# Will this change to a Trainium2 kernel pass its check?

The kernel runs 3 model parts in a row (cnx2, whispe, mpt1b) on the 8 cores of one Trainium2 chip. It is written with Tile and Bass and kept as a source tree under src/, which a build step joins into one file. The check builds it, runs it in the instruction-level simulator with the race detector on, and compares the outputs with a reference. The source before the change passes.

## The change

~~~diff
--- a/src/cnx2/down.py
+++ b/src/cnx2/down.py
@@ -1,13 +1,15 @@
 from src.cnx2.config import CHUNKS
 from src.common.partials import tile_sums
-def down(g, s, c, ready=None):
+def down(g, s, c, ready=None, only=None, ring="down1"):
     t, pe = g.t, g.lanes.pe
     for n, tile in enumerate(CHUNKS[c]):
+        if only is not None and n != only:
+            continue
         half, at = tile // 3, tile % 3 * 128
         hid = t["hid1" + "ab"[half]]
         if ready:
             pe.wait(*ready[half])
-        m = tile_sums(g, s, lambda k: hid[:, k, at:at + 128], t["wdn1"], g.rings["down1"], (t[f"yp1{c}"], n))
+        m = tile_sums(g, s, lambda k: hid[:, k, at:at + 128], t["wdn1"], g.rings[ring], (t[f"yp1{c}"], n))
         s.done(m, hid, t["wdn1"])
 def send(g, c):
     g.ex.scatter(g.t[f"yr1{c}"][:], g.t[f"yp1{c}"][:], "R (S i) t c -> S (R i) t c", sizes={"i": 16})
--- a/src/mpt1b/cache.py
+++ b/src/mpt1b/cache.py
@@ -1,11 +1,12 @@
 from src.common.consts import BF
 from src.mpt1b.config import PER
-def flip(g, s, c):
+def flip(g, s, c, ring="flip", dve_too=True):
     t, L, nc = g.t, g.lanes, g.nc
     pe, act, dve, pool = L.all
     K, KT, n = t[f"K{c}"], t[f"KT{c}"], PER // 2
-    for half, (lane, copy) in enumerate(((dve, nc.vector.tensor_copy), (act, nc.scalar.copy))):
-        at, bank = g.rings["flip"].take(pe)
+    for half in range(2):
+        lane, copy = (dve, nc.vector.tensor_copy) if dve_too and half == 0 else (act, nc.scalar.copy)
+        at, bank = g.rings[ring].take(pe)
         ps = bank[:].bitcast(BF)
         blocks = ps.rearrange("p (b h q s) -> p b q h s", h=2, q=2, s=64)
         for i in range(2 * n):
@@ -14,6 +15,6 @@
         s.done(m, K, t["ident"], bank)
         lane.wait(m)
         m = lane.mark(copy(KT[:, half * n:half * n + n, :, :, :].rearrange("p b h q s -> p (b h q s)"), ps))
-        g.rings["flip"].give(at, m)
+        g.rings[ring].give(at, m)
         s.done(m, KT, bank)
 
--- a/src/schedule.py
+++ b/src/schedule.py
@@ -19,7 +19,7 @@
 from src.whispe.qkv import qkv
 def run(g):
     b = g.banks
-    g.rings = {"flip": Ring(*b[3:7]), "down1": Ring(*b[0:6]), "down2": Ring(*(b[i] for i in (2, 4, 5, 7, 0, 3, 6)))}
+    g.rings = {"flip": Ring(*b[3:7]), "late": Ring(b[3], b[7], b[0], b[4]), "down1": Ring(*b[0:6]), "down1 rest": Ring(b[1], b[2]), "down2": Ring(*(b[i] for i in (2, 4, 5, 7, 0, 3, 6)))}
     begin(g)
     layer_1(g)
     enter_whispe(g)
@@ -74,7 +74,7 @@
             down1.down(g, s, c, ready)
         down1.send(g, c)
     with L.section("cnx2.owned") as s:
-        down1.down(g, s, 3)
+        down1.down(g, s, 3, only=0)
         m = merge(g, s, False, b[6])
         m, _ = pair_norm(g, s, "_2", b[6][:], t["z2"], b[6], config2.EPS, [m], keep=t["y0"])
         to_whispe = t["z2"], pair_blocks, (b[7], b[0]), [((t["hs2a"], t["hs2b"]), t["cols2"], config2.COL_GA, config2.COL_BA)], ([m], [m])
@@ -87,10 +87,11 @@
         g.ex.gather(t["h2" + c][:], t["hs2" + c][:], "R p k c -> S p k R c", alone=(c == "b"))
     for h in range(2):
         g.ex.gather(t["yA"][:, h, :], t["y0"][64 * h:64 * h + 16, :], "R i c -> S (R i) c")
+    with L.section("whispe.gap") as s:
+        down1.down(g, s, 3, only=1, ring="down1 rest")
+        for c in range(2, 6):
+            flip(g, s, c)
     down1.send(g, 3)
-    with L.section("whispe.gap") as s:
-        for c in range(2, 8):
-            flip(g, s, c)
     st.issue("load.o2", g.wo2[1:], after=[t["h2b"]])
     a = g.attention = Attention(g)
     with L.section("whispe.first") as s:
@@ -157,6 +158,9 @@
         to_channels(g, s, *to_mlp, chunks=(1,))
     for c in "ab":
         g.ex.gather(t["hm" + c][:], t["hsB" + c][:], "R p k c -> S p R k c")
+    with L.section("mpt1b.gap") as s:
+        for c in range(6, 8):
+            flip(g, s, c, ring="late", dve_too=False)
     st.issue("load.V2", g.V[2:] + load3.out_weights(g), after=[t["hmb"]])
 def next_token(g):
     t, b, L = g.t, g.banks, g.lanes
~~~

## Review

The diff moves the cnx2 down product of chunk 3 with only=1 and the flips of caches 6 and 7 into other sections of src/schedule.py and adds rings "late" and "down1 rest". What order do the sections in src/schedule.py have around these hunks, and which banks does each of them name?

~~~text
$ cat -n src/schedule.py | sed -n '1,80p'
1	from src.cnx2 import down as down1, grn, load as load1, norm as norm1
2	from src.cnx2.conv import conv
3	from src.cnx2.fold import fold
4	from src.cnx2.merge import merge
5	from src.cnx2.up import up
6	from src.common import consts
7	from src.common.consts import ACT
8	from src.common.norm import pair_norm
9	from src.common.order import Ring
10	from src.common.transpose import columns, pair_blocks, to_channels
11	from src.common.warm import act_table, warm
12	from src.mpt1b import config as config3, load as load3, mix as mix3, out as out3, qkv as qkv3
13	from src.mpt1b.cache import flip
14	from src.mpt1b.fold import fold as fold3
15	from src.mpt1b.scores import scores
16	from src.whispe import config as config2, load as load2, mlp, mlp_first
17	from src.whispe.attend import Attention
18	from src.whispe.oproj import oproj
19	from src.whispe.qkv import qkv
20	def run(g):
21	    b = g.banks
22	    g.rings = {"flip": Ring(*b[3:7]), "down1": Ring(*b[0:6]), "down2": Ring(*(b[i] for i in (2, 4, 5, 7, 0, 3, 6)))}
23	    begin(g)
24	    layer_1(g)
25	    enter_whispe(g)
26	    first_rows(g)
27	    own_rows(g)
28	    next_token(g)
29	    end(g)
30	def begin(g):
31	    nc, t, st = g.nc, g.t, g.stream
32	    st.issue("load.window", load1.window(g))
33	    st.issue("load.vectors1", load1.vectors(g), queue=nc.scalar)
34	    consts.identities(nc, t)
35	    with g.lanes.section("begin.warm") as s:
36	        warm(g, s, 3, g.banks[5], t["brows"], by="ones")
37	    st.issue("load.up1", load1.up_weights(g))
38	    g.K, g.V = load3.cache(g, "K"), load3.cache(g, "V")
39	    g.wo2, g.mlp2, g.w3 = load2.out_weights(g), load2.mlp(g), load3.weights(g)
40	    st.issue("load.down1", load1.down_weights(g) + load2.vectors(g) + load2.bias_rows(g) + load3.vectors(g))
41	def layer_1(g):
42	    t, b, st, L = g.t, g.banks, g.stream, g.lanes
43	    with L.section("cnx2.rows") as s:
44	        act_table(g, ACT.Gelu_apprx_tanh)
45	        m = norm1.norm(g, s, conv(g, s))
46	        norm1.channels(g, s, 0, m)
47	    with L.section("cnx2.rows2") as s:
48	        norm1.channels(g, s, 1, m)
49	    for c in range(2):
50	        norm1.send(g, c)
51	    with L.section("cnx2.gap") as s:
52	        warm(g, s, 14, b[7], t["wup1a"])
53	        fold(g, s)
54	        columns(g, s, t["rows2"], config2.N_COLS, b[0], t["cols2"])
55	    st.issue("load.K0", g.K[:5] + load1.residual(g, "xr1") + load2.qkv_weights(g), after=[t["h1b"]])
56	    consts.selections(g.nc, t)
57	    qkv3.slope_bias(g)
58	    with L.section("cnx2.up") as s:
59	        mix3.clear_weights(g, s)
60	        grn.sizes(g, s, up(g, s))
61	    grn.send(g)
62	    with L.section("cnx2.gap2") as s:
63	        flip(g, s, 0)
64	        flip(g, s, 1)
65	        columns(g, s, t["rows3"], 16, b[1], t["cols3"])
66	        warm(g, s, 4, b[7], t["wup1a"])
67	    st.issue("load.K5", g.K[5:] + g.wo2[:1], after=[t["allp1"]])
68	    for c in range(3):
69	        with L.section(f"cnx2.down{c}") as s:
70	            ready = None
71	            if c == 0:
72	                ready = grn.scale(g, s)
73	                act_table(g, ACT.Exp)
74	            down1.down(g, s, c, ready)
75	        down1.send(g, c)
76	    with L.section("cnx2.owned") as s:
77	        down1.down(g, s, 3)
78	        m = merge(g, s, False, b[6])
79	        m, _ = pair_norm(g, s, "_2", b[6][:], t["z2"], b[6], config2.EPS, [m], keep=t["y0"])
80	        to_whispe = t["z2"], pair_blocks, (b[7], b[0]), [((t["hs2a"], t["hs2b"]), t["cols2"], config2.COL_GA, config2.COL_BA)], ([m], [m])
~~~

Lines 62 to 80 answer for the first half: flips 0 and 1 lie in cnx2.gap2, the down product in cnx2.down0 to cnx2.down2 and in cnx2.owned, where merge and pair_norm use b[6] and to_whispe b[7] and b[0]. Which sections, banks and stream issues follow the second and third hunks of src/schedule.py?

~~~text
$ cat -n src/schedule.py | sed -n '81,160p'
81	        to_channels(g, s, *to_whispe, chunks=(0,))
82	    with L.section("cnx2.owned2") as s:
83	        to_channels(g, s, *to_whispe, chunks=(1,))
84	def enter_whispe(g):
85	    t, b, st, L = g.t, g.banks, g.stream, g.lanes
86	    for c in "ab":
87	        g.ex.gather(t["h2" + c][:], t["hs2" + c][:], "R p k c -> S p k R c", alone=(c == "b"))
88	    for h in range(2):
89	        g.ex.gather(t["yA"][:, h, :], t["y0"][64 * h:64 * h + 16, :], "R i c -> S (R i) c")
90	    down1.send(g, 3)
91	    with L.section("whispe.gap") as s:
92	        for c in range(2, 8):
93	            flip(g, s, c)
94	    st.issue("load.o2", g.wo2[1:], after=[t["h2b"]])
95	    a = g.attention = Attention(g)
96	    with L.section("whispe.first") as s:
97	        m_q, m_k, m_v = qkv(g, s)
98	        a.scores(s, 0, m_q, m_k)
99	        a.largest(s, 0)
100	        a.soft(s, 0)
101	        a.scores(s, 1)
102	        a.scores(s, 2, m_v)
103	        a.weigh(s, 0)
104	        a.largest(s, 1)
105	        a.value(s, 0, m_v)
106	        a.keep(s, 0)
107	    a.send_first()
108	    g.root.collect("y0", t["y0"], 4)
109	    st.issue("load.w3", g.mlp2[:1] + g.w3[:1] + g.mlp2[1:] + g.w3[1:] + load1.residual(g, "xr1B"), after=[t["rmixA"]])
110	def first_rows(g):
111	    t, b, st, L, a = g.t, g.banks, g.stream, g.lanes, g.attention
112	    with L.section("whispe.attend") as s:
113	        a.soft(s, 1)
114	        a.largest(s, 2)
115	        a.scores(s, 3)
116	        for q in range(1, 7):
117	            a.soft(s, q + 1)
118	            a.weigh(s, q)
119	            if q < 6:
120	                a.largest(s, q + 2)
121	            if q > 1:
122	                a.value(s, q - 1)
123	            if q < 5:
124	                a.scores(s, q + 3)
125	            if q > 2:
126	                a.keep(s, q - 2)
127	            if q == 4:
128	                m_o = oproj(g, s, True, b[0])
129	        m_z, m_k = pair_norm(g, s, "_A", b[0][:], t["zA"], b[0], config2.EPS, [m_o], keep=t["x2A"])
130	        act_table(g, ACT.Gelu_apprx_tanh)
131	        a.weigh(s, 7)
132	        a.value(s, 6)
133	        a.keep(s, 5)
134	        to_channels(g, s, t["zA"], pair_blocks, (b[0], b[2]), [((t["hAa"], t["hAb"]), t["cols2"], config2.COL_GM, config2.COL_BM)], ([m_z, *m_k], [m_z, a.marks["exp", 5]]))
135	        a.value(s, 7)
136	        a.keep(s, 6)
137	        a.keep(s, 7)
138	    a.send()
139	    with L.section("whispe.mlpA") as s:
140	        fold3(g, s, "q", True)
141	        mlp_first.up_down(g, s, b[0], b[2:4])
142	    mlp_first.send(g)
143	    st.issue("load.V0", g.V[:2], after=[t["rypAb"]])
144	def own_rows(g):
145	    t, b, st, L = g.t, g.banks, g.stream, g.lanes
146	    with L.section("whispe.owned") as s:
147	        fold3(g, s, "k", False)
148	        oproj(g, s, False, b[4])
149	        mlp_first.owned(g, s, b[0])
150	    mlp_first.send_owned(g)
151	    with L.section("whispe.normB") as s:
152	        m, _ = pair_norm(g, s, "_B", b[4][:], t["zB"], b[4], config2.EPS, keep=t["x2B"])
153	        merge(g, s, True, b[7])
154	        to_mlp = t["zB"], pair_blocks, (b[5], b[6]), [((t["hsBa"], t["hsBb"]), t["cols2"], config2.COL_GM, config2.COL_BM)], ([m], [m])
155	        to_channels(g, s, *to_mlp, chunks=(0,))
156	    with L.section("whispe.normB2") as s:
157	        to_channels(g, s, *to_mlp, chunks=(1,))
158	    for c in "ab":
159	        g.ex.gather(t["hm" + c][:], t["hsB" + c][:], "R p k c -> S p R k c")
160	    st.issue("load.V2", g.V[2:] + load3.out_weights(g), after=[t["hmb"]])
~~~

Line 9 of src/schedule.py imports Ring from src/common/order.py, and the diff builds two new rings on shared banks. Where are Ring, take, give, section and the done and mark methods defined, and which lines of src/ use take and give?

~~~text
$ grep -rnE 'class |def (take|give|section|done|mark|wait)\b|\.take\(|\.give\(|rings' src
src/mpt1b/cache.py:8:        at, bank = g.rings["flip"].take(pe)
src/mpt1b/cache.py:17:        g.rings["flip"].give(at, m)
src/cnx2/down.py:10:        m = tile_sums(g, s, lambda k: hid[:, k, at:at + 128], t["wdn1"], g.rings["down1"], (t[f"yp1{c}"], n))
src/schedule.py:22:    g.rings = {"flip": Ring(*b[3:7]), "down1": Ring(*b[0:6]), "down2": Ring(*(b[i] for i in (2, 4, 5, 7, 0, 3, 6)))}
src/common/partials.py:5:        at, bank = ring.take(L.pe)
src/common/partials.py:11:        ring.give(at, m)
src/common/arena.py:20:class Arena:
src/common/stream.py:1:class Stream:
src/common/order.py:2:class Lane:
src/common/order.py:5:    def mark(self, inst):
src/common/order.py:9:    def wait(self, *marks):
src/common/order.py:16:class Ring:
src/common/order.py:19:    def take(self, lane):
src/common/order.py:24:    def give(self, at, *marks):
src/common/order.py:26:class Section:
src/common/order.py:29:    def done(self, mark, *tensors):
src/common/order.py:34:class Lanes:
src/common/order.py:42:    def section(self, name):
src/common/root.py:11:class Root:
src/common/exchange.py:2:class Exchange:
src/whispe/mlp.py:19:        m = tile_sums(g, s, lambda k: t["hid2"][:, k, tile * 128:(tile + 1) * 128], t["wdn2"], g.rings["down2"], (t[f"yp2{c}"], n))
src/whispe/attend.py:5:class Attention:
src/whispe/attend.py:16:        at, bank = self.slot["S", q] = self.score.take(L.pe)
src/whispe/attend.py:24:        at, (P, mx, sm) = self.slot["P", q] = self.weight.take(self.g.lanes.dve)
src/whispe/attend.py:31:        self.score.give(at, m)
src/whispe/attend.py:42:        turn, (bank, PT) = self.slot["PT", q] = self.turned.take(pe)
src/whispe/attend.py:48:        self.weight.give(at, self.marks["exp", q])
src/whispe/attend.py:52:        self.turned.give(turn, m)
src/whispe/attend.py:57:        at, out = self.slot["O", q] = self.out.take(L.pe)
src/whispe/attend.py:73:        self.out.give(at, m)
src/build.py:43:class Module:
src/build.py:112:            self.edit(n.lineno, line.index(n.name.encode(), line.index(b"class " if isinstance(n, ast.ClassDef) else b"def ", n.col_offset) + 4), n.name, self.prefix + n.name)
~~~

Lines 84 to 160 place qkv and Attention after whispe.gap, and the new mpt1b.gap after whispe.normB2. The grep puts Ring, Section and Lanes in src/common/order.py. Which marks does take wait on, and what releases tiles and banks at the end of a section?

~~~text
$ cat -n src/common/order.py | sed -n '1,75p'
1	from contextlib import contextmanager
2	class Lane:
3	    def __init__(self, tc, engine, name):
4	        self.engine, self.sem, self.n, self.base = engine, tc.alloc_semaphore(name), 0, 0
5	    def mark(self, inst):
6	        inst.then_inc(self.sem, 1)
7	        self.n += 1
8	        return self, self.n
9	    def wait(self, *marks):
10	        need = {}
11	        for lane, n in marks:
12	            need[lane] = max(n, need.get(lane, 0))
13	        for lane, n in need.items():
14	            if n > lane.base:
15	                self.engine.wait_ge(lane.sem, n - lane.base)
16	class Ring:
17	    def __init__(self, *slots):
18	        self.slots, self.credits, self.n = slots, [()] * len(slots), 0
19	    def take(self, lane):
20	        at = self.n % len(self.slots)
21	        self.n += 1
22	        lane.wait(*self.credits[at])
23	        return at, self.slots[at]
24	    def give(self, at, *marks):
25	        self.credits[at] = marks
26	class Section:
27	    def __init__(self):
28	        self.table, self.tail = {}, []
29	    def done(self, mark, *tensors):
30	        lane, n = mark
31	        self.table.setdefault((lane.sem, n - lane.base), []).extend(t[:] for t in tensors)
32	    def last(self, lane, *tensors):
33	        self.tail.append((lane, tensors))
34	class Lanes:
35	    def __init__(self, tc):
36	        nc = tc.nc
37	        self.tc = tc
38	        self.pe, self.act, self.dve, self.pool = (
39	            Lane(tc, e, n) for e, n in ((nc.tensor, "pe"), (nc.scalar, "act"), (nc.vector, "dve"), (nc.gpsimd, "pool")))
40	        self.all = (self.pe, self.act, self.dve, self.pool)
41	    @contextmanager
42	    def section(self, name):
43	        s = Section()
44	        with self.tc.tile_critical(name=name, done=s.table):
45	            yield s
46	            for lane, tensors in s.tail:
47	                s.done((lane, lane.n), *tensors)
48	            for lane in self.all:
49	                if lane.n > lane.base:
50	                    s.done((lane, lane.n))
51	        for lane in self.all:
52	            lane.base = lane.n
~~~

Order.py lines 9 to 15 and 51 to 52 show that a mark from an earlier section produces no wait, because base rises to n, so a ring orders nothing across sections; the done table at lines 26 to 31 and 44 goes to tile_critical. The earlier grep shows tile_sums taking from its ring at src/common/partials.py line 5. Which wait and which done does tile_sums make for each bank?

~~~text
$ cat -n src/common/partials.py | sed -n '1,30p'
1	def tile_sums(g, s, lhs, w, ring, out):
2	    L, nc = g.lanes, g.nc
3	    for h, (lane, copy) in enumerate(((L.dve, nc.vector.tensor_copy), (L.act, nc.scalar.copy))):
4	        cols = slice(512 * h, 512 * h + 512)
5	        at, bank = ring.take(L.pe)
6	        for m in range(4):
7	            mm = nc.tensor.matmul(bank[:], lhs(m), w[:, m, cols], start=(m == 0), stop=(m == 3))
8	        mm = L.pe.mark(mm)
9	        lane.wait(mm)
10	        m = lane.mark(copy(out[0][:, out[1], cols], bank[:]))
11	        ring.give(at, m)
12	        s.done(mm, bank)
13	        s.done(m, bank, out[0])
14	    return mm
15	def add_terms(g, s, bank, places, terms, tensors):
16	    L, nc = g.lanes, g.nc
17	    for n, (lhs, rhs) in enumerate(terms):
18	        for h, rows in enumerate(places):
19	            m = nc.tensor.matmul(bank[rows, :], lhs(h), rhs(h, slice(512 * h, 512 * h + 512)), start=(n == 0), stop=(n == len(terms) - 1))
20	    m = L.pe.mark(m)
21	    s.done(m, bank, *tensors)
22	    return m
~~~

Partials.py lines 3 to 13 take two banks per product, with a DVE and an ACT copy, so "down1 rest" with b[1] and b[2] meets no second turn in one product. The flips of 6 and 7 and one product now come later, so hid1b, wdn1, yp13, K6 and K7 live longer. Where are these tiles placed?

~~~text
$ grep -rnE 'hid1|wdn1|yp1|yr1|"K"|K\{|KT|CHUNKS|Arena\(|"ident"|PER\b|place\(' src
src/mpt1b/mix.py:2:from src.mpt1b.config import PER
src/mpt1b/mix.py:14:            m = nc.tensor.transpose(ps[hp, 64 * q:64 * q + 64], t["P3"][hp, 64 * q:64 * q + 64], t["ident"][hp, hp])
src/mpt1b/mix.py:16:    s.done(m, t["P3"], t["ident"], b_p)
src/mpt1b/mix.py:31:            m = nc.tensor.matmul(b_m[:, 2 * b:2 * b + 2], caches[b // PER][:, b % PER, q, :], pT[:, q, b, :], start=(q == 0), stop=(q == 1))
src/mpt1b/config.py:4:CHUNKS = 8
src/mpt1b/config.py:5:PER = 64 // CHUNKS
src/mpt1b/plan.py:2:from src.mpt1b.config import CHUNKS, PER
src/mpt1b/plan.py:4:    **{f"K{c}": ("ks", 4096 * c, [128, PER, 2, 128], BF) for c in range(CHUNKS)},
src/mpt1b/plan.py:5:    **{f"V{c}": ("ks", 4096 * c, [128, PER, 2, 128], BF) for c in range(CHUNKS)},
src/mpt1b/plan.py:6:    **{f"KT{c}": ("kt", 4096 * c, [128, PER, 2, 2, 64], BF) for c in range(CHUNKS)},
src/mpt1b/cache.py:2:from src.mpt1b.config import PER
src/mpt1b/cache.py:6:    K, KT, n = t[f"K{c}"], t[f"KT{c}"], PER // 2
src/mpt1b/cache.py:12:            m = nc.tensor.transpose(blocks[:, i // 2, i % 2, :, :], K[:, half * n + i // 2, i % 2, :], t["ident"][:])
src/mpt1b/cache.py:14:        s.done(m, K, t["ident"], bank)
src/mpt1b/cache.py:16:        m = lane.mark(copy(KT[:, half * n:half * n + n, :, :, :].rearrange("p b h q s -> p (b h q s)"), ps))
src/mpt1b/cache.py:18:        s.done(m, KT, bank)
src/mpt1b/scores.py:3:from src.mpt1b.config import PAST, PER, SCALE
src/mpt1b/scores.py:8:    caches = [t[f"KT{c}"] for c in range(8)]
src/mpt1b/scores.py:12:            m = nc.tensor.matmul(b_s[:, c:c + 1], caches[b // PER][:, b % PER, h, :, :].rearrange("p q s -> p (q s)"), t["qT3"][:, c:c + 1], start=True, stop=True)
src/mpt1b/scores.py:28:    m_d = dve.mark(nc.vector.tensor_scalar(D[:], t["ident"][:], T[:, PAST:PAST + 1], sm[:, 0:1], ALU.mult, ALU.mult))
src/mpt1b/scores.py:30:    s.done(m_d, D, T, sm, t["ident"])
src/mpt1b/load.py:2:from src.mpt1b.config import CHUNKS, OUT_COLS, PER
src/mpt1b/load.py:5:    half = PER // 2
src/mpt1b/load.py:7:    for c in range(CHUNKS):
src/mpt1b/load.py:9:        loads.append((dst, [(dst[:, i:i + half, :, :].rearrange("p b q e -> p b (q e)"), src[:, c * PER + i:c * PER + i + half, :]) for i in (0, half)]))
src/mpt1b/qkv.py:18:            m = nc.tensor.transpose(ps[:, off:off + 128], t["z3"][:, at:at + 128], t["ident"][:])
src/mpt1b/qkv.py:22:    s.last(L.pe, t["z3"], t["ident"], *banks)
src/main.py:25:        arena = Arena(nc, stack)
src/cnx2/down.py:1:from src.cnx2.config import CHUNKS
src/cnx2/down.py:5:    for n, tile in enumerate(CHUNKS[c]):
src/cnx2/down.py:7:        hid = t["hid1" + "ab"[half]]
src/cnx2/down.py:10:        m = tile_sums(g, s, lambda k: hid[:, k, at:at + 128], t["wdn1"], g.rings["down1"], (t[f"yp1{c}"], n))
src/cnx2/down.py:11:        s.done(m, hid, t["wdn1"])
src/cnx2/down.py:13:    g.ex.scatter(g.t[f"yr1{c}"][:], g.t[f"yp1{c}"][:], "R (S i) t c -> S (R i) t c", sizes={"i": 16})
src/cnx2/grn.py:31:    for hid in (t["hid1a"], t["hid1b"]):
src/cnx2/config.py:6:CHUNKS = ((0, 1), (2,), (3,), (4, 5))
src/cnx2/merge.py:1:from src.cnx2.config import CHUNKS
src/cnx2/merge.py:6:    terms = [(lambda h: t["ident"][:96, at:at + rows], lambda h, cols: x[:, cols]), (lambda h: t["pick"][:, 0, :rows], lambda h, cols: t["brows"][:, cols])]
src/cnx2/merge.py:8:        for n, tile in enumerate(CHUNKS[c]):
src/cnx2/merge.py:9:            terms.append((lambda h, k=tile: t["sel"][:, k, :rows], lambda h, cols, c=c, n=n: t[f"yr1{c}"][:, n, cols]))
(82 lines in all)
~~~

The grep, cut at 40 of 82 lines, showed K and V of one index at one offset of "ks", KT at 4096*c of "kt" in src/mpt1b/plan.py lines 4 to 6, and no place for hid1a, hid1b, wdn1 or yp13. Which other tiles are placed in "kt" and "ks", and in which regions do the product's tiles lie?

~~~text
$ grep -rnE '"kt"|"ks"|"(hid1[ab]?|wdn1|yp13)": |"hid1[{]|"yp1[^"]*": |"wdn1", |def tile|def place|regions?\b' src
src/mpt1b/plan.py:4:    **{f"K{c}": ("ks", 4096 * c, [128, PER, 2, 128], BF) for c in range(CHUNKS)},
src/mpt1b/plan.py:5:    **{f"V{c}": ("ks", 4096 * c, [128, PER, 2, 128], BF) for c in range(CHUNKS)},
src/mpt1b/plan.py:6:    **{f"KT{c}": ("kt", 4096 * c, [128, PER, 2, 2, 64], BF) for c in range(CHUNKS)},
src/main.py:22:def tile_stack_cnx2_whispe_mpt1b_kernel(tc, ins, outs):
src/cnx2/plan.py:4:    "wup1a": ("wa", 0, [128, 4, 512], BF), "wup1b": ("wa", 4096, [128, 4, 512], BF), "wdn1": ("wa", 8192, [128, 4, 1024], BF),
src/cnx2/plan.py:5:    "xw": ("hd", 0, [124, 1024], BF), "hid1a": ("hd", 2048, [128, 4, 384], BF), "hid1b": ("hd", 5120, [128, 4, 384], BF),
src/cnx2/plan.py:7:    **{f"{n}1{c}": (region, 2048 * tiles[0], [128, len(tiles), 1024], BF) for n, region in (("yp", "d"), ("yr", "yr")) for c, tiles in enumerate(CHUNKS)},
src/common/partials.py:1:def tile_sums(g, s, lhs, w, ring, out):
src/common/norm.py:2:def stats_plan(names, region, at):
src/common/norm.py:5:        plan["st" + n], plan["mv" + n], plan["rs" + n] = (region, at, [128, 2, 6]), (region, at + 64, [128, 2]), (region, at + 96, [128, 1])
src/common/arena.py:8:    ("ks", 32768),
src/common/arena.py:9:    ("kt", 32768),
src/common/arena.py:26:    def place(self, name, region, at, shape, dtype):
src/common/arena.py:30:        start, room = REGIONS[region]
src/common/arena.py:33:    def place_all(self, plan):
src/common/root.py:5:PLAN = {"land_y10": ("kt", 0, [128, 2, 1024], BF), "land_y11": ("kt", 4096, [128, 2, 1024], BF)}
src/whispe/config.py:10:def tile_of(kk):
src/build.py:181:    def place(name):
~~~

In src/ the grep shows "kt" named for KT and, in src/common/root.py line 5, for land_y10 and land_y11 at 0 and 4096, below KT6 at 4096*6; "ks" is named for K and V. wdn1 lies at 8192 of "wa", hid1a and hid1b at 2048 and 5120 of "hd", yp1 in "d". Which other tiles lie in these three?

~~~text
$ grep -rnE '"(wa|hd|d)"' src
src/mpt1b/plan.py:7:    "wq3": ("wa", 0, [128, 16, 256], BF), "wk3": ("wa", 8192, [128, 16, 256], BF), "wv3": ("d", 0, [128, 16, 256], BF),
src/mpt1b/plan.py:9:    "rmix3": ("h1", 8192, [128, 8, 128], BF), "ry2": ("hd", 0, [128, 8, 128], BF),
src/cnx2/plan.py:4:    "wup1a": ("wa", 0, [128, 4, 512], BF), "wup1b": ("wa", 4096, [128, 4, 512], BF), "wdn1": ("wa", 8192, [128, 4, 1024], BF),
src/cnx2/plan.py:5:    "xw": ("hd", 0, [124, 1024], BF), "hid1a": ("hd", 2048, [128, 4, 384], BF), "hid1b": ("hd", 5120, [128, 4, 384], BF),
src/cnx2/plan.py:6:    "diag": ("d", 0, [128, 56, 128], BF),
src/cnx2/plan.py:7:    **{f"{n}1{c}": (region, 2048 * tiles[0], [128, len(tiles), 1024], BF) for n, region in (("yp", "d"), ("yr", "yr")) for c, tiles in enumerate(CHUNKS)},
src/common/arena.py:6:    ("wa", 16384),
src/common/arena.py:10:    ("d", 14336),
src/common/arena.py:12:    ("hd", 8192),
src/whispe/plan.py:11:    "rypAa": ("hd", 4096, [128, 256], BF), "rypAb": ("hd", 4608, [128, 256], BF), "rsA": ("hd", 5120, [128, 512], BF),
src/whispe/plan.py:12:    "hid2": ("d", 8192, [128, 4, 512], BF),
~~~

The grep closes the places: the other tiles on the places of wdn1, hid1 and yp13 are wk3, the ryp and rsA tiles, hid2 and diag, and no look has yet shown one of them written before whispe.gap. Line 153 of src/schedule.py puts merge True on b[7], a bank of "late", and line 149 puts owned on b[0]. Does next_token still read b[7], b[0], b[3] or b[4] after mpt1b.gap?

~~~text
$ cat -n src/schedule.py | sed -n '157,220p'
157	        to_channels(g, s, *to_mlp, chunks=(1,))
158	    for c in "ab":
159	        g.ex.gather(t["hm" + c][:], t["hsB" + c][:], "R p k c -> S p R k c")
160	    st.issue("load.V2", g.V[2:] + load3.out_weights(g), after=[t["hmb"]])
161	def next_token(g):
162	    t, b, L = g.t, g.banks, g.lanes
163	    with L.section("mpt1b.queries") as s:
164	        act_table(g, ACT.Exp)
165	        m = mlp_first.total(g, s)
166	        m, _ = pair_norm(g, s, "_3", t["y1A"][:], t["z3"], t["y1A"], config3.EPS, [m])
167	        m = qkv3.channels(g, s, b[1:3], [m])
168	        qkv3.queries(g, s, b[0], m)
169	    g.root.collect("y0B", t["y0B"], 4)
170	    with L.section("mpt1b.scores") as s:
171	        m_w = fold3(g, s, "v", False)
172	        m = scores(g, s, b[1], b[2])
173	        m = *m, qkv3.values(g, s, b[3], m_w)
174	        act_table(g, ACT.Gelu_apprx_tanh)
175	        for n, bank in enumerate((b[4], b[5], b[7], b[1])):
176	            if n == 3:
177	                L.pe.wait(*m)
178	            mlp.up(g, s, n, bank)
179	        mix3.mix(g, s, b[0], b[2], b[6], m)
180	    mix3.send(g)
181	    for n in ("y0", "y0B"):
182	        g.root.store(n, g.outs[0], t["rmix3"])
183	    with L.section("whispe.down0") as s:
184	        mlp.down(g, s, 0)
185	    mlp.send(g, 0)
186	    for c in (1, 2):
187	        with L.section(f"whispe.down{c}") as s:
188	            mlp.down(g, s, c)
189	        mlp.send(g, c)
190	def end(g):
191	    t, b, L = g.t, g.banks, g.lanes
192	    with L.section("mpt1b.project") as s:
193	        out3.residual(g, s, (b[1], b[3]))
194	        out3.project(g, s, b[0])
195	    out3.send(g)
196	    for c in range(2):
197	        with L.section(f"whispe.total{c}") as s:
198	            mlp.total(g, s, c, b[6])
199	        g.root.gather(f"y1{c}", t[f"y1{c}"])
200	        g.root.store_gathered(f"y1{c}", g.outs[1])
201	    with L.section("mpt1b.finish") as s:
202	        out3.finish(g, s)
203	    out3.store(g)
~~~

Lines 161 to 203 pass b[0] to queries, b[3] to values, b[4] and b[7] to mlp.up, but do not show whether helpers read old contents. Line 44 of src/common/order.py gives the ordering between sections to tile_critical. How do the libraries treat the done table?

~~~text
$ grep -rnE 'tile_critical|done: |done=|\bdone\b.*(tensor|critical|semaphore|sem)' lib/concourse
(library or docs, not printed)
~~~

The grep does not yet show the treatment of the table; it points to lib/concourse/tile_rust.pyi lines 849 and 854, where tile_critical takes done. This read asks what a section waits for on entry and how the section's semaphores count.

~~~text
$ cat -n lib/concourse/tile_rust.pyi | sed -n '845,920p'
(library or docs, not printed)
~~~

The stub at lines 849 to 855 shows the signature alone, so entry waits and how the semaphores count remain open. Line 153 of src/schedule.py fills b[7] by merge True just before mpt1b.gap would overwrite it through "late". Does src/cnx2/merge.py copy b[7] out and list the reader in done, and does merge False need yr13?

~~~text
$ cat -n src/cnx2/merge.py | sed -n '1,40p'
1	from src.cnx2.config import CHUNKS
2	from src.common.partials import add_terms
3	def merge(g, s, rest, bank):
4	    t, L, nc = g.t, g.lanes, g.nc
5	    rows, at, chunks, x = (32, 64, (3,), t["xr1B"]) if rest else (64, 0, (0, 1, 2), t["xr1"])
6	    terms = [(lambda h: t["ident"][:96, at:at + rows], lambda h, cols: x[:, cols]), (lambda h: t["pick"][:, 0, :rows], lambda h, cols: t["brows"][:, cols])]
7	    for c in chunks:
8	        for n, tile in enumerate(CHUNKS[c]):
9	            terms.append((lambda h, k=tile: t["sel"][:, k, :rows], lambda h, cols, c=c, n=n: t[f"yr1{c}"][:, n, cols]))
10	    used = [x] + [t[n] for n in ("ident", "pick", "brows", "sel")] + [t[f"yr1{c}"] for c in chunks]
11	    m = add_terms(g, s, bank, [slice(rows * h, rows * h + rows) for h in range(2)], terms, used)
12	    if rest:
13	        L.act.wait(m)
14	        s.done(L.act.mark(nc.scalar.copy(t["y0B"][:], bank[:64, :])), bank, t["y0B"])
15	    return m
~~~

Merge.py answers both questions: lines 12 to 14 copy b[7] to y0B on ACT and list the bank in done within whispe.normB, and line 5 gives merge False chunks 0 to 2, so yr13 is not needed there. The looks left open how tile_critical enforces the table and resets semaphores, and old contents of b[0], b[3], b[4]. Does the changed kernel pass?

## Verdict

1. The change moves tile 5 of chunk 3 of the cnx2 down product to whispe.gap, before the scatter of yp13, and the flips of caches 6 and 7 to the new section mpt1b.gap.
2. Merge False reads chunks 0 to 2 (merge.py line 5), so the later scatter blocks nothing in cnx2.owned; merge True comes in whispe.normB.
3. Ring credits give no wait across sections (order.py lines 14, 51 and 52). Inside whispe.gap, b[1] and b[2] are taken once each and are disjoint from the flip ring b[3:7], whose repeat turns wait on credits. Inside mpt1b.gap, four takes meet four different banks.
4. K6, K7 share "ks" with V6, V7, which load.V2 fills and which is issued after mpt1b.gap. KT6 and KT7 have no neighbour in "kt" above 8192. wk3 lies on wdn1; load.w3 is issued after whispe.gap. hid2 and the tiles over hid1 likely come later too.
5. The greatest risk is a live bank under "late". b[7] is copied to y0B within whispe.normB and listed in done (merge.py lines 13 and 14). Whether b[0], b[3] or b[4] still holds needed sums was not read and stays open; likely not.
6. Both the product and the flips list tiles and banks in done. How tile_critical enforces that was not shown and stays open; it is unchanged and likely sufficient.

Forecast: passes.

## The check

~~~text
tile_stack_cnx2_whispe_mpt1b.py: 40 modules, 1310 lines
Relative error of output 0 in the simulator: 2.859e-03
Relative error of output 1 in the simulator: 4.537e-03
Relative error of output 2 in the simulator: 5.955e-03
1 passed
~~~

## What the pass rests on

The changed kernel passed, with relative errors of 2.859e-03, 4.537e-03 and 5.955e-03, which does not show why. In whispe.gap two rings serve one section, and take waits on the credits of its own ring alone. Does the race detector report an access when the last bank of "down1 rest" is also the next bank of "flip"?

The choice of b[1] and b[2] for "down1 rest" keeps the product apart from the "flip" ring, b[3:7], in whispe.gap. Flips 0 and 1 made four takes, so the next flip takes b[3], and its credit from cnx2.gap2 lies at or below the lane's base and gives no wait. With b[3] as the second bank of "down1 rest", the transposes of flip 2 on PE follow the second half's matmuls without waiting for the ACT copy of b[3] into yp13. The kernel should fail with a data race.

~~~diff
--- a/src/schedule.py
+++ b/src/schedule.py
@@ -19,7 +19,7 @@
 from src.whispe.qkv import qkv
 def run(g):
     b = g.banks
-    g.rings = {"flip": Ring(*b[3:7]), "late": Ring(b[3], b[7], b[0], b[4]), "down1": Ring(*b[0:6]), "down1 rest": Ring(b[1], b[2]), "down2": Ring(*(b[i] for i in (2, 4, 5, 7, 0, 3, 6)))}
+    g.rings = {"flip": Ring(*b[3:7]), "late": Ring(b[3], b[7], b[0], b[4]), "down1": Ring(*b[0:6]), "down1 rest": Ring(b[1], b[3]), "down2": Ring(*(b[i] for i in (2, 4, 5, 7, 0, 3, 6)))}
     begin(g)
     layer_1(g)
     enter_whispe(g)
~~~

Data race: the race detector likely raises RaceCondition in the run, on bank b[3], between the PE transpose of flip 2 in src/mpt1b/cache.py and the ACT copy at line 10 of src/common/partials.py.

~~~text
tile_stack_cnx2_whispe_mpt1b.py: 40 modules, 1310 lines
E   concourse.bass_interp.WorkerRaceCondition: Worker process crashed during simulation: 1 (exit code 1), 2 (exit code 1), 3 (exit code 1), 4 (exit code 1), 5 (exit code 1), 6 (exit code 1), 7 (exit code 1)
E   Worker 1 raised bass_rust.PsumBankConflict: PSUM bank conflict (core 0): Activation READ(bank3) and the earlier PE WRITE(bank3) both use PSUM bank 3, partitions 0-31, and nothing orders them: the earlier instruction is PE instruction #283 and engine Activation is only synchronized with PE instructions through #275. Two engines may not access one 2048-byte PSUM bank within the same 32-partition quadrant at the same time, reads included and whether or not their bytes overlap (here partitions 0-127 on PE and 0-127 on Activation): the bank is one single-ported RAM per partition and the hardware does not arbitrate. On trn2 the NEFF runs to completion and NRT reports TRAINIUM_NC_ERROR_TYPE_PSUM_COLLISION (NRT_EXEC_COMPLETED_WITH_ERR, code 1004), a colliding read can return corrupted data and a colliding Activation or DVE write is mostly dropped; measured for every pairing of a PE write, an Activation read or write and a DVE read or write in one block, clean across quadrants and across banks. Order the two with a semaphore wait, or put them on different banks. (neuron-cc's scheduler fen
E   Prior Instruction I-1072 :  PE Matmult out=[dt.bfloat16@bank3_set+832:[[1024, 128], [128, 2], [1, 64]]] in=[dt.bfloat16@timed_kernel/ident_94_set:[[128, 128], [1, 128]], dt.bfloat16@timed_kernel/K2_224_set+896:[[2048, 128], [1, 128]]] start_tensor_calc=True stop_tensor_calc=True is_transpose=True tile_size=(128, 128) tile_position=(0, 0)  update:S[pe]++1 layer=timed_kernel
E   Current Instruction I-1064 : ACT TensorCopy wait:S[pe]>=36 out=[dt.bfloat16@timed_kernel/yp13_123_set+1536:[[2048, 128], [1, 512]]] in=[dt.float32@bank3_set:[[512, 128], [1, 512]]]  update:S[act]++1 layer=timed_kernel
E   Prior WRITE AP: PhysicalAccessPattern(ap=[[1024, 128], [128, 2], [1, 64]], offset=832, dtype=dt.bfloat16, dynamic_ap_info=None, memref='bank3', memsetref='bank3_set', shape_register=None, bass_ap=None)
E   Current READ AP: PhysicalAccessPattern(ap=[[512, 128], [1, 512]], offset=0, dtype=dt.float32, dynamic_ap_info=None, memref='bank3', memsetref='bank3_set', shape_register=None, bass_ap=None)
E   Prior Instruction Traceback:
E     File "test_sim_stack_cnx2_whispe_mpt1b.py", line 1161, in test_tile_stack_cnx2_whispe_mpt1b
E       _rtest()
E     File "test_sim_stack_cnx2_whispe_mpt1b.py", line 867, in test_tile_stack_cnx2_whispe_mpt1b
E       _ret = tile_stack_cnx2_whispe_mpt1b_kernel(tc, ins, outs)
E     File "src/main.py:37, in tile_stack_cnx2_whispe_mpt1b_kernel
E       schedule__run(g)
E     File "src/schedule.py:25, in schedule__run
E       schedule__enter_whispe(g)
E     File "src/schedule.py:93, in schedule__enter_whispe
E       mpt1b_cache__flip(g, s, c)
E     File "src/mpt1b/cache.py:13, in mpt1b_cache__flip
E       m = nc.tensor.transpose(blocks[:, i // 2, i % 2, :, :], K[:, half * n + i // 2, i % 2, :], t["ident"][:])
E   Current Instruction Traceback:
E     File "test_sim_stack_cnx2_whispe_mpt1b.py", line 1161, in test_tile_stack_cnx2_whispe_mpt1b
E       _rtest()
E     File "test_sim_stack_cnx2_whispe_mpt1b.py", line 867, in test_tile_stack_cnx2_whispe_mpt1b
E       _ret = tile_stack_cnx2_whispe_mpt1b_kernel(tc, ins, outs)
E     File "src/main.py:37, in tile_stack_cnx2_whispe_mpt1b_kernel
E       schedule__run(g)
E     File "src/schedule.py:25, in schedule__run
E       schedule__enter_whispe(g)
E     File "src/schedule.py:91, in schedule__enter_whispe
E       cnx2_down__down(g, s, 3, only=1, ring="down1 rest")
E     File "src/cnx2/down.py:12, in cnx2_down__down
E       m = common_partials__tile_sums(g, s, lambda k: hid[:, k, at:at + 128], t["wdn1"], g.rings[ring], (t[f"yp1{c}"], n))
E     File "src/common/partials.py:10, in common_partials__tile_sums
E       m = lane.mark(copy(out[0][:, out[1], cols], bank[:]))
E   (The other workers' errors are in this exception's `raised`, and on stderr.)
1 failed
~~~

## Why

In whispe.gap the moved product takes b[1] and b[2] from "down1 rest", while the flips take b[3:7] from "flip". Ring.take in src/common/order.py waits on its own ring's credits alone, and Lane.wait skips marks at or below base, so separate banks keep the product's copies apart from flip 2's transposes. With b[3] as the second bank, worker 1 raised PsumBankConflict on bank 3: nothing ordered ACT's copy into yp13 and flip 2's PE transpose. The runs do not isolate the late flips of caches 6 and 7, or how sections are ordered.

In whispe.gap, reusing a "flip" bank held where the earlier copy's mark was that ring's credit, and failed where that copy belonged to another ring and nothing ordered it and the next transposes.

Read before the verdict: src/schedule.py:1-80, src/schedule.py:81-160, src/common/order.py:1-75, src/common/partials.py:1-30, src/schedule.py:157-220, lib/concourse/tile_rust.pyi:845-920, src/cnx2/merge.py:1-40.
